# Will this change to a Trainium2 kernel pass its check?

The kernel runs 3 model parts in a row (dcn, ernie, nllbd) on the 8 cores of one Trainium2 chip. It is written with Tile and Bass and kept as a source tree under src/, which a build step joins into one file. The check builds it, runs it in the instruction-level simulator with the race detector on, and compares the outputs with a reference. The source before the change passes.

## The change

~~~diff
--- a/src/common/consts.py
+++ b/src/common/consts.py
@@ -23,6 +23,7 @@
     ident, ones, masks, swap = (kit.sb(n) for n in ("ident", "ones", "masks", "swap"))
     nc.gpsimd.memset(ones[:], 1.0)
     nc.gpsimd.memset(kit.sb("power")[:], -0.5)
+    nc.gpsimd.memset(kit.sb("fence")[:], 1.0)
     nc.gpsimd.affine_select(out=ident[:], in_=ones[:], pattern=[[-1, P]], compare_op=ALU.is_equal, fill=0.0, base=0, channel_multiplier=1)
     nc.gpsimd.memset(kit.sb("ones32")[:], 1.0)
     nc.gpsimd.tensor_copy(out=kit.sb("ident32")[:], in_=ident[:])
--- a/src/common/pipeline.py
+++ b/src/common/pipeline.py
@@ -12,7 +12,7 @@
         self.kit, self.total = kit, 0
         self.filled, self.emptied = (kit.tc.alloc_semaphore(name) for name in ("filled", "emptied"))
         self.steps = Steps(kit, "steps", kit.nc.vector)
-    def run(self, name: str, engine, fills, empty, tensors: list) -> None:
+    def run(self, name: str, engine, fills, empty, tensors: list, pieces: list = ()) -> None:
         done: dict = {}
         with self.kit.tc.tile_critical(name=name, done=done):
             count = 0
@@ -22,5 +22,7 @@
                 last.then_inc(self.filled, 1)
                 engine.wait_ge(self.filled, self.total)
                 empty(count - 1).then_inc(self.emptied, 1)
-            done[(self.emptied, count)] = tensors
+            for i, piece in enumerate(pieces[: count - 1]):
+                done[(self.emptied, i + 1)] = [piece]
+            done[(self.emptied, count)] = [*tensors, *pieces[count - 1 :]]
 
--- a/src/dcn/cross.py
+++ b/src/dcn/cross.py
@@ -3,16 +3,19 @@
 from src.dcn.plan import KO
 def sources(kit, layer: int) -> list:
     return [kit.sb("dcn.xT")] if layer == 0 else [kit.sb("dcn.x1T"), kit.sb("dcn.x1T.other")]
+def weights(kit, layer: int) -> list:
+    return [kit.sb(f"dcn.c0.{i}") for i in range(KO)] if layer == 0 else [kit.sb("dcn.c1.0")]
 def products(kit, layer: int) -> list:
-    weight, tiles = kit.sb(f"dcn.c{layer}.0"), sources(kit, layer)
+    tiles, ws = sources(kit, layer), weights(kit, layer)
     rhs = [tile[:, :, k, :] for tile in tiles for k in range(2 * KO // len(tiles))]
-    return [(lambda n, k=k: weight[:, k, n * P : (n + 1) * P], rhs[k]) for k in range(2 * KO)]
+    per = 2 * KO // len(ws)
+    return [(lambda n, k=k: ws[k // per][:, k % per, n * P : (n + 1) * P], rhs[k]) for k in range(2 * KO)]
 def start(kit, ring) -> list:
     tiles = banks(ring, KO)
     begin(kit, tiles, products(kit, 0), who=slice(0, 1))
     return tiles
 def run(kit, layer: int, tiles: list) -> None:
-    nc, weight = kit.nc, kit.sb(f"dcn.c{layer}.0")
+    nc = kit.nc
     first, out = kit.sb("dcn.firstT"), kit.sb(f"dcn.x{layer + 1}T")
     prev = first if layer == 0 else kit.sb("dcn.x1T")
     parts = [kit.sb("dcn.part", i) for i in range(len(tiles))]
@@ -28,7 +31,7 @@
             steps.need(products[j])
             last = nc.vector.tensor_tensor(out=out[:, :, n, :], in0=parts[i][:, j], in1=prev[:, :, n, :], op=ALU.add)
         return last
-    touched = [weight, *sources(kit, layer), first, out, kit.sb("dcn.cols"), *tiles, *parts]
+    touched = [*weights(kit, layer), *sources(kit, layer), first, out, kit.sb("dcn.cols"), *tiles, *parts]
     filling = fills(kit, tiles, products(kit, layer), starts=layer > 0, who=slice(None) if layer else slice(1, 2))
     kit.pipeline.run(f"dcn_c{layer}", nc.vector, filling, empty, unique(touched))
     if layer == 0:
--- a/src/dcn/deep.py
+++ b/src/dcn/deep.py
@@ -3,15 +3,14 @@
 from src.dcn.config import WHO
 from src.dcn.pairs import banks, begin, crossed, fills
 from src.dcn.plan import KH, KO
-def _relu(kit, name: str, tiles: list, filling, out, bias: str, sources: list) -> None:
+def _relu(kit, name: str, tiles: list, filling, outs: list, bias: str, sources: list) -> None:
     def empty(i: int):
         for j in range(2):
-            n = 2 * i + j
-            last = kit.nc.scalar.activation(out=out[:, :, n, :], in_=tiles[i][:, j], func=ACT.Relu, bias=kit.vec.col(bias, n), scale=1.0)
+            last = kit.nc.scalar.activation(out=outs[i][:, :, j, :], in_=tiles[i][:, j], func=ACT.Relu, bias=kit.vec.col(bias, 2 * i + j), scale=1.0)
         return last
-    kit.pipeline.run(name, kit.nc.scalar, filling, empty, [*sources, out, kit.sb("dcn.cols"), *tiles])
+    kit.pipeline.run(name, kit.nc.scalar, filling, empty, [*sources, kit.sb("dcn.cols"), *tiles], outs)
 def first(kit, ring) -> None:
-    xT, out = kit.sb("dcn.xT"), kit.sb("dcn.h1T")
+    xT, outs = kit.sb("dcn.xT"), [kit.sb(f"dcn.h1T.{i}") for i in range(KH // 2)]
     weights = [kit.sb(f"dcn.d1.{half}") for half in range(2)]
     tiles = banks(ring, KH)
     def filling():
@@ -19,35 +18,38 @@
             w, n0 = weights[i // 2], 2 * (i % 2)
             terms = [(lambda n, k=k: w[:, k, (n0 + n) * P : (n0 + n + 1) * P], xT[:, :, k, :]) for k in range(KD)]
             yield from fills(kit, [tile], terms)
-    _relu(kit, "dcn_d1", tiles, filling(), out, "dcn_b_d1", [xT, *weights])
-    kit.net.swap_pairs("dcn.h1T.other", crossed(out))
-def _second(kit, part: int) -> list:
-    w, hidden = kit.sb(f"dcn.d2.{part}"), kit.sb(("dcn.h1T", "dcn.h1T.other")[part])
-    return [(lambda n, k=k: w[:, k, n * P : (n + 1) * P], hidden[:, :, k, :]) for k in range(KH)]
+    _relu(kit, "dcn_d1", tiles, filling(), outs, "dcn_b_d1", [xT, *weights])
+    for half in range(2):
+        pieces = [crossed(outs[2 * half + i], slice(2 * i, 2 * i + 2)) for i in range(2)]
+        kit.net.swap_pairs(f"dcn.h1T.other.{half}", [piece for both in pieces for piece in both])
+def _second(kit, part: int, blocks=range(KH)) -> list:
+    w = kit.sb(f"dcn.d2.{part}")
+    hidden = lambda k: kit.sb(f"dcn.h1T.{k // 2}")[:, :, k % 2] if part == 0 else kit.sb(f"dcn.h1T.other.{k // 4}")[:, :, k % 4]
+    return [(lambda n, k=k: w[:, k, n * P : (n + 1) * P], hidden(k)) for k in blocks]
 def start_second(kit, ring) -> list:
     tiles = banks(ring, KO)
     begin(kit, tiles, _second(kit, 0))
     return tiles
 def second(kit, tiles: list) -> None:
-    touched = [kit.sb("dcn.h1T.other"), kit.sb("dcn.d2.1")]
-    _relu(kit, "dcn_d2", tiles, fills(kit, tiles, _second(kit, 1), starts=False), kit.sb("dcn.h2T"), "dcn_b_d2", touched)
+    half = KH // 2
+    begin(kit, tiles, _second(kit, 1, range(half)), starts=False)
+    outs = [kit.sb(f"dcn.h2T.{i}") for i in range(KO // 2)]
+    filling = fills(kit, tiles, _second(kit, 1, range(half, KH)), starts=False, by_bank=True)
+    _relu(kit, "dcn_d2", tiles, filling, outs, "dcn_b_d2", [kit.sb("dcn.h1T.other.1"), kit.sb("dcn.d2.1")])
 def last(kit, ring) -> list:
-    nc, h2T, out = kit.nc, kit.sb("dcn.h2T"), kit.sb("dcn.sum.out")
-    own = []
-    for who in reversed(range(WHO)):
-        for half in range(2):
-            cols = slice(half * HALF, (half + 1) * HALF)
-            ps = ring.next((P, HALF), F32)
-            pairs = [(h2T[:, who, k, :], kit.sb(f"dcn.d3.{half}")[:, k, :]) for k in range(KO)]
-            if who:
-                accumulate(nc, ps[:], pairs)
-                copy = nc.vector.tensor_copy if half else nc.scalar.copy
-                copy(out=out[:, cols], in_=ps[:])
-            else:
-                rows = [kit.vec.row(name, half * HALF, HALF) for name in ("dcn_b_n", "dcn_b_d3")]
-                accumulate(nc, ps[:], [(kit.sb("ones")[:1, :], row) for row in rows] + pairs, last=False)
-                own.append(ps)
-        if who:
-            kit.net.swap_pairs("dcn.sum.in", [(lambda landing: landing, out[:])])
+    nc, out = kit.nc, kit.sb("dcn.sum.out")
+    halves = [slice(half * HALF, (half + 1) * HALF) for half in range(2)]
+    pairs = lambda who, half: [(kit.sb(f"dcn.h2T.{k // 2}")[:, who, k % 2, :], kit.sb(f"dcn.d3.{half}")[:, k, :]) for k in range(KO)]
+    own = [ring.next((P, HALF), F32) for _ in halves]
+    for ps, cols in zip(own, halves):
+        accumulate(nc, ps[:], [(kit.sb("ones")[:2, :], kit.sb("dcn.two")[:, cols])], last=False)
+    for half, cols in enumerate(halves):
+        ps = ring.next((P, HALF), F32)
+        accumulate(nc, ps[:], pairs(1, half))
+        copy = nc.vector.tensor_copy if half else nc.scalar.copy
+        copy(out=out[:, cols], in_=ps[:])
+    kit.net.swap_pairs("dcn.sum.in", [(lambda landing: landing, out[:])])
+    for half, ps in enumerate(own):
+        accumulate(nc, ps[:], pairs(0, half), first=False, last=False)
     return own
 
--- a/src/dcn/pairs.py
+++ b/src/dcn/pairs.py
@@ -2,17 +2,19 @@
 from src.dcn.config import TOKENS, WHO
 def banks(ring, n_tiles: int) -> list:
     return [ring.next((P, 2, WHO, TOKENS), F32) for _ in range(n_tiles // 2)]
-def fills(kit, tiles: list, terms: list, starts: bool = True, stops: bool = True, who: slice = slice(None)):
-    for t, (weight, rhs) in enumerate(terms):
-        for n in range(2 * len(tiles)):
-            begins, ends = t == 0 and n % 2 == 0, t == len(terms) - 1 and n % 2 == 1
-            out = tiles[n // 2][:, n % 2, who, :]
-            mm = kit.nc.tensor.matmul(out, lhsT=weight(n), rhs=rhs[:, who, :], start=starts and begins, stop=stops and ends)
-            if stops and ends:
-                yield mm
-def begin(kit, tiles: list, terms: list, who: slice = slice(None)) -> None:
-    for _ in fills(kit, tiles, terms, stops=False, who=who):
+def fills(kit, tiles: list, terms: list, starts: bool = True, stops: bool = True, who: slice = slice(None), by_bank: bool = False):
+    blocks = [range(2 * i, 2 * i + 2) for i in range(len(tiles))] if by_bank else [range(2 * len(tiles))]
+    for some in blocks:
+        for t, (weight, rhs) in enumerate(terms):
+            for n in some:
+                begins, ends = t == 0 and n % 2 == 0, t == len(terms) - 1 and n % 2 == 1
+                out = tiles[n // 2][:, n % 2, who, :]
+                mm = kit.nc.tensor.matmul(out, lhsT=weight(n), rhs=rhs[:, who, :], start=starts and begins, stop=stops and ends)
+                if stops and ends:
+                    yield mm
+def begin(kit, tiles: list, terms: list, who: slice = slice(None), starts: bool = True) -> None:
+    for _ in fills(kit, tiles, terms, starts, stops=False, who=who):
         pass
-def crossed(src) -> list:
-    return [(lambda out, to=1 - who: out[:, to], src[:, who]) for who in range(WHO)]
+def crossed(src, at: slice = slice(None)) -> list:
+    return [(lambda out, to=1 - who: out[:, to, at], src[:, who]) for who in range(WHO)]
 
--- a/src/dcn/plan.py
+++ b/src/dcn/plan.py
@@ -7,18 +7,21 @@
 KO, KH = OWN // P, HIDDEN // P
 GROUPS = [
     Group("dcn.cols", {"dcn_b_c0": OWN, "dcn_b_d1": HIDDEN, "dcn_b_c1": OWN, "dcn_b_d2": OWN}, "dcn.in", "dcn.in", "dcn.c1"),
-    Group("dcn.rows", dict.fromkeys(("dcn_b_c2", "dcn_b_n", "dcn_b_d3"), D), "dcn.in", "", "dcn.c2"),
+    Group("dcn.rows", {"dcn_b_c2": D}, "dcn.in", "", "dcn.c2"),
 ]
 WEIGHTS = {"c0": (KD, OWN, "c0"), "d1": (KD, HIDDEN, "d1"), "c1": (KD, OWN, "c1"), "d2": (2 * KH, OWN, "c1"), "c2": (KD, D, "c2"), "d3": (KO, D, "d3")}
 def pieces(name: str) -> list[tuple[str, int, int]]:
     k_tiles, columns, _ = WEIGHTS[name]
+    if name == "c0":
+        return [(f"dcn.c0.{i}", 2 * i, 0) for i in range(k_tiles // 2)]
     if name == "d3":
         return [(f"dcn.d3.{i}", 0, i * HALF) for i in range(2)]
     return [(f"dcn.{name}.{i}", k, c) for i, (k, c) in enumerate((k, c) for k in range(0, k_tiles, KD) for c in range(0, columns, HALF))]
 def slots() -> list[Slot]:
     out = []
     for name, (k_tiles, _, stage) in WEIGHTS.items():
-        out += [Slot(slot, (P, min(k_tiles, KD), HALF), BF16, "dcn.in", f"dcn.{stage}") for slot, _, _ in pieces(name)]
+        deep = 2 if name == "c0" else min(k_tiles, KD)
+        out += [Slot(slot, (P, deep, HALF), BF16, "dcn.in", f"dcn.{stage}") for slot, _, _ in pieces(name)]
     return out + [
         Slot("dcn.x", (P, D), BF16, "dcn.in", "dcn.c2"),
         Slot("dcn.x.other", (P, D), BF16, "dcn.in", "dcn.in"),
@@ -27,8 +30,9 @@
         Slot("dcn.x1T", (P, WHO, KO, TOKENS), BF16, "dcn.c0", "dcn.c1"),
         Slot("dcn.x2T", (P, WHO, KO, TOKENS), BF16, "dcn.c1", "dcn.c2"),
         Slot("dcn.part", (P, 2, WHO, TOKENS), F32, "dcn.c0", "dcn.c1", copies=2),
-        Slot("dcn.h1T", (P, WHO, KH, TOKENS), BF16, "dcn.d1", "dcn.d2"),
-        Slot("dcn.h2T", (P, WHO, KO, TOKENS), BF16, "dcn.c1", "dcn.d3"),
+        *(Slot(f"dcn.h1T.{i}", (P, WHO, 2, TOKENS), BF16, "dcn.d1", "dcn.c1") for i in range(KH // 2)),
+        *(Slot(f"dcn.h2T.{i}", (P, WHO, 2, TOKENS), BF16, "dcn.c1", "dcn.d3") for i in range(KO // 2)),
+        Slot("dcn.two", (2, D), BF16, "dcn.in", "dcn.d3"),
         Slot("dcn.sum.out", (P, D), BF16, "dcn.d3", "dcn.c2"),
         Slot("dcn.x3", (P, D), F32, "dcn.c2", "dcn.c2"),
         Slot("dcn.gain", (P, D), BF16, "dcn.d1", "dcn.c2"),
@@ -40,7 +44,7 @@
 def landings(born: str) -> list[Slot]:
     return [
         Slot("dcn.x1T.other", (P, WHO, KO, TOKENS), BF16, born, "dcn.c1"),
-        Slot("dcn.h1T.other", (P, WHO, KH, TOKENS), BF16, born, "dcn.c1"),
+        *(Slot(f"dcn.h1T.other.{i}", (P, WHO, KH // 2, TOKENS), BF16, born, "dcn.c1") for i in range(2)),
         Slot("dcn.x2T.other", (P, KO, TOKENS), BF16, born, "dcn.c2"),
         Slot("dcn.sum.in", (P, D), BF16, born, "dcn.c2"),
     ]
@@ -50,7 +54,8 @@
         def source(kit):
             cols = kit.ins[f"dcn_w_{name}"][:, column : column + HALF]
             if name in ("c0", "d1", "d3"):
-                return cols.rearrange("(k p) n -> p k n", p=P)
+                blocks = cols.rearrange("(k p) n -> p k n", p=P)
+                return blocks[:, first_k : first_k + 2, :] if name == "c0" else blocks
             which = kit.parity if half == 0 else 1 - kit.parity
             halves = cols.rearrange("(h k p) n -> p h k n", h=2, p=P)
             return halves[:, bass.ds(which, 1), :, :].rearrange("p h k n -> p (h k) n")
@@ -61,6 +66,7 @@
     return Load(slot, tuple((lambda tile, h=h: tile[:, h * half : (h + 1) * half, :], rows(h)) for h in range(2)))
 def loads() -> dict[str, list[Load]]:
     gain = whole("dcn.gain", lambda kit: kit.ins["dcn_g_n"].partition_broadcast(P))
-    out = {"cols": [GROUPS[0].load()], "rows": [GROUPS[1].load(), gain]}
+    two = [(lambda tile, i=i: tile[i : i + 1, :], lambda kit, i=i: kit.ins[("dcn_b_n", "dcn_b_d3")[i]].unsqueeze(0)) for i in range(2)]
+    out = {"cols": [GROUPS[0].load()], "two": [Load("dcn.two", tuple(two))], "rows": [GROUPS[1].load(), gain]}
     return out | {name: [_piece(name, *piece) for piece in pieces(name)] for name in WEIGHTS}
 
--- a/src/dcn/tail.py
+++ b/src/dcn/tail.py
@@ -32,10 +32,12 @@
     for cols in HALVES:
         x3 = kit.sb("dcn.x3")[:, cols]
         kit.nc.vector.scalar_tensor_tensor(out=x3, in0=x3, scalar=mean, in1=kit.sb("dcn.gain")[:, cols], op0=ALU.subtract, op1=ALU.mult)
+def total(kit, sums) -> None:
+    for cols, ps in zip(HALVES, sums):
+        accumulate(kit.nc, ps[:], [(kit.sb("ident")[:], kit.sb("dcn.sum.in")[:, cols])], first=False)
 def finish(kit, sums) -> None:
-    nc, x3, y, ident = kit.nc, kit.sb("dcn.x3"), kit.sb("dcn.y"), kit.sb("ident")
+    nc, x3, y = kit.nc, kit.sb("dcn.x3"), kit.sb("dcn.y")
     for half, (cols, ps) in enumerate(zip(HALVES, sums)):
-        accumulate(nc, ps[:], [(ident[:], kit.sb("dcn.sum.in")[:, cols])], first=False)
         nc.vector.scalar_tensor_tensor(out=y[:, cols], in0=x3[:, cols], scalar=kit.sb("dcn.rstd")[:], in1=ps[:], op0=ALU.mult, op1=ALU.add)
         junk, total = kit.sb("ernie.junk", half)[:], kit.sb("ernie.ss")[:, half : half + 1]
         if half:
--- a/src/ernie/enter.py
+++ b/src/ernie/enter.py
@@ -25,14 +25,17 @@
     root(kit, ss[:, 0:1], P)
     yield DVE, 0.4, yT[:]
     gain(FIRST)
-    rstd = yield from spread(kit, ring, ss[:, 0:1], kit.sb("ernie.diag")[:], kit.sb("perm32")[:])
     for part in range(PARTS):
+        if part < 2:
+            some = (FIRST, REST)[part]
+            rstd = yield from spread(kit, ring, ss[:, 0:1], kit.sb("ernie.diag")[:, some], kit.sb("perm32")[:, some])
         if part == 1:
             yield DVE, 0.8, yT[:]
             gain(REST)
         yield DVE, 0.4, rstd[:]
         cols = slice(part * SHARE, (part + 1) * SHARE)
-        over = rstd[:, cols].unsqueeze(1).broadcast_to([P, KD, SHARE])
+        at = slice(cols.start - some.start, cols.stop - some.start)
+        over = rstd[:, at].unsqueeze(1).broadcast_to([P, KD, SHARE])
         nc.vector.tensor_tensor(out=kit.sb(f"ernie.hT.{'abc'[part]}")[:], in0=gained[:, :, cols], in1=over, op=ALU.mult)
         if part == 0:
             yield POOL, 0.1, kit.sb("ernie.hT.a")[:]
--- a/src/plan.py
+++ b/src/plan.py
@@ -38,7 +38,7 @@
     held = lambda event, *groups: [replace(load, after=event) for group in groups for load in group]
     return [
         *d["c0"], *d["cols"],
-        *held("dcn.x", d["d1"][:1]), *d["d1"][1:], *d["d2"][:1], *d["c1"], *d["d2"][1:], *d["d3"], *d["rows"][:1], *d["c2"], *d["rows"][1:],
+        *held("dcn.x", d["d1"][:1]), *d["d1"][1:], *d["d2"][:1], *d["c1"], *d["two"], *d["d2"][1:], *d["d3"], *d["rows"][:1], *d["c2"], *d["rows"][1:],
         *e["cols"], *e["rope"], *n["vectors"][:1], *n["vectors"][2:], *e["heads"], *n["memory"],
         *held("ernie.hT.all.a", e["out"], n["vectors"][1:2], e["up"], e["down"]),
         *held("ernie.h2T.all.a", n["narrow"], n["out"]),
--- a/src/schedule.py
+++ b/src/schedule.py
@@ -5,6 +5,7 @@
 from src.common.mm import warm
 from src.common.vectors import Vectors
 from src.common.model import PE, POOL
+from src.common.norms import root
 from src.common.weave import AFTER, Chain, weave
 from src.dcn import cross, deep, pairs, tail
 from src.dcn import enter as dcn_enter
@@ -72,10 +73,12 @@
     kit.enter("dcn.d3")
     sums = deep.last(kit, kit.ring(4, 4))
     kit.enter("dcn.c2")
+    root(kit, kit.sb("fence")[:1, 1:2], 1)
     tail.cross(kit, kit.ring(0, 4))
+    tail.total(kit, sums)
     tail.norm(kit)
     rope.double(kit)
-    warm(kit, 44)
+    warm(kit, 40)
     kit.vec.turn("ernie.cols", kit.ring(3, 1))
     kit.model.reset()
     tail.finish(kit, sums)
~~~

## Review

The diff writes kit.sb("fence") in src/common/consts.py and reads its column 1 through root in src/schedule.py, but no hunk declares a slot of that name. Where is fence declared and used, how is root defined, and where is accumulate defined, which the src/dcn/deep.py hunk now calls with first=False and last=False?

~~~text
$ grep -rnE 'fence|def root|def accumulate|ernie\.diag|perm32|"power"|def spread|swap_pairs|class Arena|def sb\(|def enter|def ring' src
src/ernie/plan.py:75:        Slot("ernie.diag", (P, MINE), F32, "ernie.norm", "ernie.norm"),
src/ernie/enter.py:28:    rstd = yield from spread(kit, ring, ss[:, 0:1], kit.sb("ernie.diag")[:], kit.sb("perm32")[:])
src/nllbd/leave.py:14:    kit.nc.gpsimd.memset(kit.sb("fence")[:], 0.0)
src/schedule.py:36:            kit.outputs["out1.c"].finish(fence=True)
src/dcn/cross.py:35:        kit.net.swap_pairs("dcn.x1T.other", crossed(out))
src/dcn/cross.py:37:        kit.net.swap_pairs("dcn.x2T.other", [(lambda landing: landing, out[:, 1])])
src/dcn/deep.py:23:    kit.net.swap_pairs("dcn.h1T.other", crossed(out))
src/dcn/deep.py:51:            kit.net.swap_pairs("dcn.sum.in", [(lambda landing: landing, out[:])])
src/common/mm.py:6:def accumulate(nc, out, pairs, first: bool = True, last: bool = True):
src/common/kit.py:31:    def enter(self, stage: str) -> None:
src/common/outputs.py:22:    def finish(self, fence: bool = False) -> None:
src/common/outputs.py:26:        if fence:
src/common/outputs.py:27:            kit.nc.gpsimd.memset(kit.sb("fence")[:], 0.0)
src/common/arena.py:70:class Arena:
src/common/arena.py:81:    def sb(self, name: str, copy: int = 0):
src/common/arena.py:94:    def ring(self, first: int, count: int, more: tuple = ()) -> Ring:
src/common/consts.py:14:        Slot("perm32", (P, ERNIE), F32, first, perm_last),
src/common/consts.py:15:        Slot("power", (P, 1), F32, first, last),
src/common/consts.py:18:        Slot("fence", (1, 8), F32, first, last),
src/common/consts.py:25:    nc.gpsimd.memset(kit.sb("power")[:], -0.5)
src/common/consts.py:40:        for name in ("perm", "perm32"):
src/common/exchange.py:30:        self.kit.nc.gpsimd.tensor_copy(out=self.kit.sb("fence")[:1, :1], in_=some[:1, :1])
src/common/exchange.py:37:            fence = kit.nc.gpsimd.memset(kit.sb("fence")[:], 0.0)
src/common/exchange.py:39:            kit.tc.add_manual_dep(fence.ins, inst.ins.name, sync, reason="sends behind a landed exchange")
src/common/exchange.py:69:    def swap_pairs(self, name: str, pieces: list) -> None:
src/common/norms.py:4:def root(kit, out, rows: int) -> None:
src/common/norms.py:5:    kit.nc.gpsimd.tensor_tensor(out=out, in0=out, in1=kit.sb("power")[:rows, :], op=ALU.pow)
src/common/norms.py:18:def spread(kit, ring, column, diag, eye):
~~~

That grep showed fence as a (1, 8) F32 slot at consts.py:18, root as an in-place Pool pow by power (norms.py:5), accumulate at mm.py:6, and zero memsets of fence at exchange.py:37, outputs.py:27 and leave.py:14. Following exchange.py:37 and the new swap_pairs calls: when is that memset issued, what does the fence read, and how does swap_pairs index its landings and semaphores?

~~~text
$ cat -n src/common/exchange.py | sed -n '1,80p'
1	from contextlib import contextmanager
2	from concourse import mybir
3	from concourse.libnrt import get_dma_mask_from_physical
4	from concourse.replica_groups import PhysicalAddress, logical_to_physical_core_id
5	from src.common.dims import CORES, GROUPS
6	from src.common.model import POOL
7	from src.common.weave import AFTER
8	ARM = mybir.EngineType.Pool
9	FIXED, RATE = 5.0, 0.11e6
10	ALL_ENGINES = 16
11	def address(arm, rank: int):
12	    logical = arm.logical - arm.logical % CORES + rank
13	    return PhysicalAddress.from_phys(logical_to_physical_core_id(logical, arm.node_id_4), node_id=arm.node_id_4)
14	def target(arm, rank: int) -> dict:
15	    pa = address(arm, rank)
16	    return {"pid": pa.pnc, "routing_id": pa.rid, "dma_engine_mask": get_dma_mask_from_physical(arm.pa.phys, pa.phys)}
17	def incoming(arm, rank: int) -> int:
18	    return get_dma_mask_from_physical(address(arm, rank).phys, arm.pa.phys).bit_count()
19	class Exchange:
20	    def __init__(self, kit, cc, landings: dict):
21	        self.kit, self.cc, self.landings = kit, cc, landings
22	        self.sem = dict(zip(landings, cc.sems, strict=True))
23	        self.rings_free = 0.0
24	        self.last = None
25	    def _touch(self, name: str) -> None:
26	        some = self.landings[name]
27	        while len(some.shape) > 2:
28	            some = some[:, 0]
29	        readers, self.kit.model.readers = self.kit.model.readers, {}
30	        self.kit.nc.gpsimd.tensor_copy(out=self.kit.sb("fence")[:1, :1], in_=some[:1, :1])
31	        self.kit.model.readers = readers
32	    def _read(self, name: str, inst) -> None:
33	        kit = self.kit
34	        self.last = None if self.last == name else self.last
35	        kit.event(name, inst)
36	        if name in kit.hooks:
37	            fence = kit.nc.gpsimd.memset(kit.sb("fence")[:], 0.0)
38	            sync = mybir.DependencyInfo(mybir.DependencyClass.Sync, mybir.DependencyReason.DATA)
39	            kit.tc.add_manual_dep(fence.ins, inst.ins.name, sync, reason="sends behind a landed exchange")
40	            for send in kit.hooks[name]:
41	                send()
42	    def _broadcast(self, name: str, src, **form) -> None:
43	        if name not in self.kit.exchanges and self.last:
44	            self._touch(self.last)
45	            self.last = None
46	        model, out, sem = self.kit.model, self.landings[name], self.sem[name]
47	        inc = self.cc.remote_dma_broadcast_einops(out, src, remote_sem=sem, **form)
48	        self.cc.wait_inc(sem, inc, acquire=[out])
49	        start = max(model.free[POOL], model.when_written(src))
50	        model.free[POOL] = start + 0.05
51	        nbytes = out.nbytes() / RATE
52	        if name in self.kit.exchanges:
53	            arrival = start + self.kit.exchanges[name] + 0.5 * max(0.0, self.rings_free - start)
54	        else:
55	            arrival = max(start, self.rings_free) + nbytes + FIXED
56	        self.rings_free = max(start, self.rings_free) + nbytes
57	        model.arrives(out, arrival)
58	        self.kit.flags.add(f"{name}.sent")
59	        if name in self.kit.exchanges:
60	            model.readers[out.tensor.name] = lambda inst: self._read(name, inst)
61	            self.last = name
62	    def gather(self, name: str, src, pattern: str, sizes=None) -> None:
63	        self._broadcast(name, src, repeat=pattern, sizes=sizes)
64	    def scatter(self, name: str, src, pattern: str, sizes=None) -> None:
65	        self._broadcast(name, src, rearrange=pattern, sizes=sizes)
66	    def landed(self, name: str):
67	        if f"{name}.sent" not in self.kit.flags:
68	            yield AFTER, f"{name}.sent"
69	    def swap_pairs(self, name: str, pieces: list) -> None:
70	        out, sem = self.landings[name], self.sem[name]
71	        for arm in self.kit.tc.SwitchCoreId([ARM]):
72	            for piece, src in pieces:
73	                self.cc.remote_dma(piece(out), src, remote_sem=sem, **target(arm, arm.logical % CORES ^ 1))
74	        self.cc.wait_inc(sem, ALL_ENGINES * len(pieces), acquire=[out])
75	    def to_first(self, name: str, piece, src) -> None:
76	        sem = self.sem[name]
77	        for arm in self.kit.tc.SwitchCoreId([ARM]):
78	            rank = arm.logical % CORES
79	            if rank:
80	                self.cc.remote_dma(piece(rank), src, remote_sem=sem, **target(arm, 0))
~~~

Exchange.py lines 32-39 zero all of fence when a landing named in kit.hooks is first read, and swap_pairs uses one semaphore per landing with 16 per piece. Following the src/schedule.py hunk: in what stage order do the DCN steps run, do any hooked exchanges come before the new root, and which rings does each stage take?

~~~text
$ cat -n src/schedule.py | sed -n '16,95p'
16	from src.nllbd import enter as nllbd_enter
17	from src.nllbd import leave as nllbd_leave
18	from src.nllbd import mlp as nllbd_mlp
19	OUTPUTS = {"out0": (4, SHARE), "out1.a": (1, SHARE // 2), "out1.e": (1, SHARE // 2), "out1.b": (1, SHARE), "out1.c": (1, SHARE)}
20	EXCHANGES = {
21	    "ernie.hT.all.a": 8.0, "ernie.osum.in.a": 6.0, "ernie.h2T.all.a": 5.2, "ernie.part.in.a": 5.2,
22	    "nllbd.in": 5.5, "nllbd.part.in.o": 4.8, "nllbd.x.all.o": 4.8, "nllbd.part.in.co": 4.8, "nllbd.x.all.co": 4.8,
23	    "nllbd.part.in.down": 4.4,
24	}
25	def run(tc, ins, outs) -> None:
26	    with tc.sbuf_pool(name="sbuf", bufs=1) as sbuf, tc.psum_pool(name="psum", bufs=1) as psum, tc.manual_schedule():
27	        kit = Kit(tc, ins, outs, sbuf, psum, plan.STAGES, plan.slots(), plan.loads())
28	        kit.vec = Vectors(kit, plan.GROUPS)
29	        landings = {name: kit.sb(name)[:] for name in plan.LANDINGS}
30	        landings |= {name: outputs.landing(kit, name, *sizes) for name, sizes in OUTPUTS.items()}
31	        with exchange.opened(kit, landings) as kit.net:
32	            dcn(kit)
33	            kit.exchanges, kit.outputs = EXCHANGES, make_outputs(kit)
34	            weave(kit, chains(kit))
35	            kit.enter("end.fill")
36	            kit.outputs["out1.c"].finish(fence=True)
37	            nllbd_leave.finish(kit)
38	        kit.enter("end")
39	        print("MODEL", kit.model.trace_log)
40	        print("LOG", kit.model.free[PE], [(n, round(t, 1)) for n, t in kit.log])
41	def make_outputs(kit) -> dict:
42	    y0, ya, yb, yc = (kit.sb(name) for name in ("dcn.y", "ernie.y.a", "ernie.y.b", "ernie.y.c"))
43	    half, out = SHARE // 2, lambda name, *args, **more: outputs.Output(kit, name, *args, **more)
44	    every = [
45	        out("out0", y0[:], 0, 0, blocks=4, pieces=4),
46	        out("out1.a", ya[:], 1, 0, part=(1, 2)),
47	        out("out1.e", yb[:half, :], 1, 0, part=(0, 2)),
48	        out("out1.b", yb[half:, :], 1, 1),
49	        out("out1.c", yc[:], 1, 2),
50	    ]
51	    return {o.name: o for o in every}
52	def dcn(kit) -> None:
53	    consts.make(kit)
54	    dcn_enter.load(kit)
55	    kit.enter("dcn.in")
56	    warm(kit, 76)
57	    turns = kit.ring(2, 4)
58	    dcn_enter.turned(kit, turns, 0)
59	    kit.enter("dcn.c0")
60	    tiles = cross.start(kit, kit.ring(0, 2))
61	    dcn_enter.turned(kit, turns, 1)
62	    dcn_enter.own_channels(kit)
63	    kit.vec.turn("dcn.cols", kit.ring(6, 1))
64	    cross.run(kit, 0, tiles)
65	    kit.enter("dcn.d1")
66	    deep.first(kit, kit.ring(2, 4))
67	    kit.enter("dcn.d2")
68	    sums = deep.start_second(kit, kit.ring(2, 2))
69	    kit.enter("dcn.c1")
70	    cross.run(kit, 1, pairs.banks(kit.ring(0, 2), 4))
71	    deep.second(kit, sums)
72	    kit.enter("dcn.d3")
73	    sums = deep.last(kit, kit.ring(4, 4))
74	    kit.enter("dcn.c2")
75	    tail.cross(kit, kit.ring(0, 4))
76	    tail.norm(kit)
77	    rope.double(kit)
78	    warm(kit, 44)
79	    kit.vec.turn("ernie.cols", kit.ring(3, 1))
80	    kit.model.reset()
81	    tail.finish(kit, sums)
82	def long_chain(kit):
83	    high, stage, landed = kit.ring(6, 2), kit.stage, kit.net.landed
84	    y0, y1a = kit.outputs["out0"], kit.outputs["out1.a"]
85	    kit.hooks = {
86	        "ernie.hT.all.a": [lambda: ernie_enter.gather(kit, 1)],
87	        "ernie.osum.in.a": [lambda: ernie_enter.gather(kit, 2)],
88	        "ernie.h2T.all.a": [lambda: y0.send(1)],
89	        "nllbd.in": [lambda: y0.send(1)],
90	        "nllbd.part.in.o": [y1a.own],
91	        "nllbd.x.all.co": [y0.finish, y1a.finish],
92	    }
93	    yield from stage("ernie.norm", ernie_enter.run(kit, kit.ring(0, 4)))
94	    yield from rope.tables(kit, kit.ring(2, 2))
95	    yield PE, 0.2
~~~

Schedule.py showed dcn running before kit.hooks is set at line 85, and deep.last taking kit.ring(4, 4) at line 73 with warm at line 78 after it. The diff now takes the two own banks first, leaving their groups open across tail.cross. From accumulate in src/common/mm.py: what start and stop flags result, and which bank does warm write?

~~~text
$ cat -n src/common/mm.py | sed -n '1,40p'
1	from src.common.dims import F32, P
2	from src.common.model import FAST, LEAST, PE, Emptied
3	WARM_BANK, DUMMY = 5, 128
4	def busy(count: int, columns: int) -> float:
5	    return count * max(LEAST, columns * FAST)
6	def accumulate(nc, out, pairs, first: bool = True, last: bool = True):
7	    done, pairs = [], list(pairs)
8	    for i, (lhsT, rhs) in enumerate(pairs):
9	        done.append(nc.tensor.matmul(out, lhsT=lhsT, rhs=rhs, start=first and i == 0, stop=last and i == len(pairs) - 1))
10	    return done[0]
11	def in_units(nc, ps, out, pairs, columns: int, unit: float = 0.6, first: bool = True, last: bool = True):
12	    pairs = list(pairs)
13	    step = max(1, round(unit / busy(1, columns)))
14	    for a in range(0, len(pairs), step):
15	        part = pairs[a : a + step]
16	        yield PE, busy(len(part), columns), *([Emptied(ps)] if a == 0 and first else []), part[0][1], part[-1][1], part[0][0]
17	        accumulate(nc, out, part, first and a == 0, last and a + step >= len(pairs))
18	def turn(kit, ps, src, rows: int) -> None:
19	    kit.nc.tensor.transpose(out=ps, in_=src, identity=kit.sb("ident")[:rows, :rows])
20	def token_major(kit, ps, lhsT, k_tiles: int, weight, rows=()):
21	    nc, ones = kit.nc, kit.sb("ones")
22	    tokens = ps.shape[0]
23	    pairs = [(ones[:1, :tokens], row) for row in rows] + [(lhsT(k), weight(k)) for k in range(k_tiles)]
24	    return accumulate(nc, ps, pairs)
25	def warm(kit, count: int = 1) -> None:
26	    if count > 0:
27	        some = kit.sb("warm")
28	        ps = kit.arena.bank(WARM_BANK, (P, DUMMY), F32, "ps_warm")
29	        kit.model.for_nobody = True
30	        accumulate(kit.nc, ps[:], [(some[:, :P], some[:, :DUMMY])] * count)
31	        kit.model.for_nobody = False
~~~

The grep pointed to Arena, sb and ring in src/common/arena.py lines 70 to 94. The diff changes the slot sizes of dcn.c0, dcn.h1T and dcn.h2T, the last stage of dcn.h1T and the order of ring.next. How does the arena place slots against each other, and how does the ring hand out banks?

~~~text
$ cat -n src/common/arena.py | sed -n '28,107p'
28	def place(slots: list[Slot], stages: list[Stage], margins=MARGINS[-1]) -> tuple[dict[str, int], int]:
29	    near, far = margins
30	    at = {s.name: (i, s) for i, s in enumerate(stages)}
31	    life = {}
32	    for s in slots:
33	        (a, born), (b, dies) = at[s.born], at[s.dies]
34	        assert s.name not in life and born.start <= dies.end, s.name
35	        life[s.name] = (a, born, b, dies)
36	    def before(x, y) -> bool:
37	        (_, _, end, dies), (start, born, _, _) = x, y
38	        if dies.chain == born.chain:
39	            return end < start and dies.end + near <= born.start
40	        return dies.end + far <= born.start
41	    def apart(x, y) -> bool:
42	        return before(x, y) or before(y, x)
43	    done: list[tuple[int, int, tuple]] = []
44	    offsets = {}
45	    for slot in sorted(slots, key=lambda s: (-s.nbytes, life[s.name][0], life[s.name][2])):
46	        mine = life[slot.name]
47	        busy = sorted((lo, hi) for lo, hi, other in done if not apart(mine, other))
48	        start = 0
49	        for lo, hi in busy:
50	            if start + slot.nbytes <= lo:
51	                break
52	            start = max(start, hi)
53	        offsets[slot.name] = start
54	        done.append((start, start + slot.nbytes, mine))
55	    return offsets, max(hi for _, hi, _ in done)
56	class Ring:
57	    def __init__(self, arena: "Arena", first: int, count: int, more: tuple = ()):
58	        assert first + count <= BANKS
59	        self.arena, self.banks, self.count, self.turn = arena, [*range(first, first + count), *more], count + len(more), 0
60	    def next(self, shape, dtype, name: str = "ps"):
61	        nbytes = size_of(dtype)
62	        for d in shape[1:]:
63	            nbytes *= d
64	        wide = -(-nbytes // BANK)
65	        if self.turn % self.count + wide > self.count:
66	            self.turn = 0
67	        bank = self.banks[self.turn % self.count]
68	        self.turn = (self.turn + wide) % self.count
69	        return self.arena.bank(bank, shape, dtype, name)
70	class Arena:
71	    def __init__(self, sbuf, psum, slots: list[Slot], stages: list[Stage], limit: int):
72	        self.sbuf, self.psum = sbuf, psum
73	        self.slots = {s.name: s for s in slots}
74	        for margins in MARGINS:
75	            self.offsets, self.total = place(slots, stages, margins)
76	            if self.total <= limit:
77	                break
78	        assert self.total <= limit, f"the plan takes {self.total} bytes of a partition, {limit} are there"
79	        self.tiles: dict[tuple[str, int], object] = {}
80	        self.bank_of: dict[str, int] = {}
81	    def sb(self, name: str, copy: int = 0):
82	        slot = self.slots[name]
83	        copy %= slot.copies
84	        if (name, copy) not in self.tiles:
85	            offset = self.offsets[name] + copy * slot.stride
86	            tile = self.sbuf.tile(list(slot.shape), slot.dtype, offset=offset, name=f"{name.replace('.', '_')}_{copy}")
87	            self.tiles[name, copy] = tile
88	        return self.tiles[name, copy]
89	    def bank(self, bank: int, shape, dtype, name: str):
90	        assert shape[0] <= P
91	        tile = self.psum.tile(list(shape), dtype, offset=bank * BANK, name=name)
92	        self.bank_of[tile[:].tensor.name] = bank
93	        return tile
94	    def ring(self, first: int, count: int, more: tuple = ()) -> Ring:
95	        return Ring(self, first, count, more)
~~~

Mm.py line 3 sets WARM_BANK to 5 and line 28 takes it; the arena's ring walks banks upward, so ring(4, 4) likely gives own banks 4 and 5, both still to be read by tail.finish when warm(kit, 40) runs. What do the docs say Tile does when a new tile at an explicit offset overlaps a tile that has later readers?

~~~text
$ grep -rnE 'overlap|released|deadlock|use.after|stale|tile_critical|manual_schedule' docs
(library or docs, not printed)
~~~

Docs/SKILL.md lines 167-168 pointed to pool.tile(..., offset=N) and tile_critical in programming-models/02-tile.md, without giving the overlap rule. What does that page say of two tiles at one explicit offset, of an old tile read later, and of done maps with several counts of one semaphore?

~~~text
$ grep -rnE 'offset|overlap|releas|deadlock|done=|done\[|done map|`done`|manual_schedule' docs/trainium-docs/programming-models/02-tile.md
(library or docs, not printed)
~~~

The Tile page, line 48, says of tiles placed with offset= that the first write of one waits for the last use of the tiles written there before it. Under manual_schedule, warm on bank 5 would then wait for finish's read of own[1]. Which engine evacuates vec.turn, and what do HALF, OWN, D and FIRST, REST equal?

~~~text
$ grep -rnE 'def turn|def row|def col\b|\.turn\(|^(HALF|OWN|D|KD|P|WHO|TOKENS|HIDDEN|FIRST|REST|PARTS|SHARE|MINE|ERNIE|FIRST, REST|BANK|BANKS|MARGINS).*=|dcn_b_|"dcn\.(d1|d2|c1|d3|c2)":' src
src/main.py:6:        **{f"dcn_b_{n}": ("hbm",) for n in ("c0", "c1", "d1", "d2")},
src/ernie/config.py:3:PARTS = 3
src/ernie/config.py:4:MINE = PARTS * SHARE
src/ernie/config.py:5:TOKENS = CORES * MINE
src/ernie/config.py:8:DIM = 128
src/ernie/config.py:9:HIDDEN = 384
src/ernie/rope.py:27:def turn_pairs(kit, ring, raw, out, cols, name: str, turn: int):
src/ernie/enter.py:6:FIRST, REST = slice(0, SHARE), slice(SHARE, MINE)
src/ernie/attention.py:30:    def turned(i: int, block: int, head: int, probs):
src/nllbd/config.py:1:TOKENS = 96
src/nllbd/config.py:5:DIM = 64
src/nllbd/config.py:6:HIDDEN = 512
src/nllbd/columns.py:9:PAIRS = P // 2
src/nllbd/memory.py:5:def turned(kit, ring):
src/schedule.py:63:    kit.vec.turn("dcn.cols", kit.ring(6, 1))
src/schedule.py:79:    kit.vec.turn("ernie.cols", kit.ring(3, 1))
src/schedule.py:96:    kit.vec.turn("nllbd.turned", kit.ring(7, 1))
src/schedule.py:103:    kit.vec.turn("nllbd.norms", high)
src/dcn/cross.py:23:            n, bias = 2 * i + j, kit.vec.col(f"dcn_b_c{layer}", 2 * i + j)
src/dcn/config.py:1:TOKENS = 128
src/dcn/config.py:3:HIDDEN = 1024
src/dcn/config.py:4:OWN = 512
src/dcn/config.py:5:WHO = 2
src/dcn/tail.py:21:        token_major(kit, ps, x2T, 2 * KO, lambda k: w[:, k, within], [kit.vec.row("dcn_b_c2", quarter * n, n)])
src/dcn/plan.py:9:    Group("dcn.cols", {"dcn_b_c0": OWN, "dcn_b_d1": HIDDEN, "dcn_b_c1": OWN, "dcn_b_d2": OWN}, "dcn.in", "dcn.in", "dcn.c1"),
src/dcn/plan.py:10:    Group("dcn.rows", dict.fromkeys(("dcn_b_c2", "dcn_b_n", "dcn_b_d3"), D), "dcn.in", "", "dcn.c2"),
src/dcn/plan.py:49:    def rows(half: int):
src/dcn/enter.py:13:def turned(kit, ring, who: int) -> None:
src/dcn/deep.py:22:    _relu(kit, "dcn_d1", tiles, filling(), out, "dcn_b_d1", [xT, *weights])
src/dcn/deep.py:33:    _relu(kit, "dcn_d2", tiles, fills(kit, tiles, _second(kit, 1), starts=False), kit.sb("dcn.h2T"), "dcn_b_d2", touched)
src/dcn/deep.py:47:                rows = [kit.vec.row(name, half * HALF, HALF) for name in ("dcn_b_n", "dcn_b_d3")]
src/common/model.py:3:PE, SCALAR, DVE, POOL = "PE", "SCALAR", "DVE", "POOL"
src/common/mm.py:18:def turn(kit, ps, src, rows: int) -> None:
src/common/arena.py:4:MARGINS = ((16.0, 20.0), (12.0, 15.0), (8.0, 15.0), (5.0, 12.0), (1.0, 10.0))
src/common/dims.py:2:P = 128
src/common/dims.py:5:SHARE = 32
src/common/dims.py:7:D = 1024
src/common/dims.py:8:KD = D // P
src/common/dims.py:9:BANK = 2048
src/common/dims.py:10:BANKS = 8
(50 lines in all)
~~~

The schedule calls kit.vec.turn("ernie.cols", kit.ring(3, 1)) on line 79, between warm and tail.finish, and Vectors is imported from src.common.vectors in the diff's schedule context. Which engine reads the turned PSUM tile there, and does that instruction stand ahead of the reads of own[1] in finish?

~~~text
$ cat -n src/common/vectors.py | sed -n '1,60p'
1	from dataclasses import dataclass
2	from src.common.arena import Slot
3	from src.common.dims import BF16, F32, P
4	from src.common.stream import Load
5	@dataclass(frozen=True)
6	class Group:
7	    name: str
8	    vectors: dict
9	    born: str
10	    turned: str
11	    dies: str
12	    @property
13	    def unit(self) -> int:
14	        return P if self.turned else 1
15	    @property
16	    def at(self) -> dict[str, int]:
17	        places, place = {}, 0
18	        for name, length in self.vectors.items():
19	            places[name] = place
20	            place += length // self.unit
21	        return places
22	    @property
23	    def size(self) -> int:
24	        return sum(self.vectors.values()) // self.unit
25	    def slots(self) -> list[Slot]:
26	        if not self.turned:
27	            return [Slot(self.name, (1, self.size), BF16, self.born, self.dies)]
28	        raw = Slot(f"{self.name}.raw", (self.size, P), BF16, self.born, self.turned)
29	        return [raw, Slot(self.name, (P, self.size), F32, self.turned, self.dies)]
30	    def load(self) -> Load:
31	        def part(name: str):
32	            a, n = self.at[name], self.vectors[name] // self.unit
33	            if self.turned:
34	                return lambda tile: tile[a : a + n, :], lambda kit: kit.ins[name].rearrange("(k p) -> k p", p=P)
35	            return lambda tile: tile[:, a : a + n], lambda kit: kit.ins[name].unsqueeze(0)
36	        return Load(f"{self.name}.raw" if self.turned else self.name, tuple(part(name) for name in self.vectors))
37	class Vectors:
38	    def __init__(self, kit, groups: list[Group]):
39	        self.kit, self.groups = kit, {g.name: g for g in groups}
40	        self.home = {name: g for g in groups for name in g.vectors}
41	    def turn(self, group: str, ring) -> None:
42	        kit, n = self.kit, self.groups[group].size
43	        ps = ring.next((P, n), BF16)
44	        kit.nc.tensor.transpose(out=ps[:], in_=kit.sb(f"{group}.raw")[:], identity=kit.sb("ident")[:n, :n])
45	        kit.nc.vector.tensor_copy(out=kit.sb(group)[:], in_=ps[:])
46	    def col(self, name: str, k: int):
47	        group = self.home[name]
48	        i = group.at[name] + k
49	        return self.kit.sb(group.name)[:, i : i + 1]
50	    def cols(self, name: str, count: int, tokens: int):
51	        group = self.home[name]
52	        a = group.at[name]
53	        return self.kit.sb(group.name)[:, a : a + count].unsqueeze(2).broadcast_to([P, count, tokens])
54	    def row(self, name: str, start: int, width: int):
55	        group = self.home[name]
56	        a = group.at[name] + start
57	        return self.kit.sb(group.name)[:, a : a + width]
~~~

The src/dcn/tail.py hunk moves the accumulate of dcn.sum.in out of finish into total, so finish should hold no matmul of its own in front of its reads. Which engines and tiles do the existing cross, norm and finish use, and in what order?

~~~text
$ cat -n src/dcn/tail.py | sed -n '1,60p'
1	from concourse import bass
2	from src.common.dims import ACT, ALU, F32, HALF, P
3	from src.common.mm import accumulate, token_major
4	from src.common.norms import bn, bn_end
5	from src.common.weave import straight
6	from src.dcn.config import EPS
7	from src.dcn.plan import KO
8	HALVES = [slice(half * HALF, (half + 1) * HALF) for half in range(2)]
9	def cross(kit, ring) -> None:
10	    nc, x, x3, n = kit.nc, kit.sb("dcn.x"), kit.sb("dcn.x3"), HALF // 2
11	    own, other = kit.sb("dcn.x2T")[:, 0], kit.sb("dcn.x2T.other")
12	    x2T = lambda k: own[:, k, :] if k < KO else other[:, k - KO, :]
13	    back = ring.next((P, 2, KO, P), F32)
14	    products = [ring.next((P, 2, n), F32) for _ in HALVES]
15	    for k in range(KO):
16	        accumulate(nc, back[:, 0, k, :], [(x2T(k), kit.sb("ident")[:])])
17	    for quarter in range(4):
18	        half, part = divmod(quarter, 2)
19	        cols, within = slice(quarter * n, (quarter + 1) * n), slice(part * n, (part + 1) * n)
20	        ps, w = products[quarter % 2][:, half, :], kit.sb(f"dcn.c2.{half}")
21	        token_major(kit, ps, x2T, 2 * KO, lambda k: w[:, k, within], [kit.vec.row("dcn_b_c2", quarter * n, n)])
22	        nc.vector.tensor_tensor(out=x3[:, cols], in0=ps, in1=x[:, cols], op=ALU.mult)
23	        if quarter == 0:
24	            for k in range(KO):
25	                accumulate(nc, back[:, 1, k, :], [(x2T(KO + k), kit.sb("ident")[:])])
26	        which = kit.parity_dve if half == 0 else 1 - kit.parity_dve
27	        turned = back[:, bass.ds(which, 1), 2 * part : 2 * part + 2, :].rearrange("p h a b -> p (h a b)")
28	        nc.vector.tensor_tensor(out=x3[:, cols], in0=x3[:, cols], in1=turned, op=ALU.add)
29	        bn(kit, x3, P, "dcn", quarter, 4)
30	def norm(kit) -> None:
31	    mean, _ = straight(bn_end(kit, P, "dcn", EPS, kit.sb("dcn.stat")[:]))
32	    for cols in HALVES:
33	        x3 = kit.sb("dcn.x3")[:, cols]
34	        kit.nc.vector.scalar_tensor_tensor(out=x3, in0=x3, scalar=mean, in1=kit.sb("dcn.gain")[:, cols], op0=ALU.subtract, op1=ALU.mult)
35	def finish(kit, sums) -> None:
36	    nc, x3, y, ident = kit.nc, kit.sb("dcn.x3"), kit.sb("dcn.y"), kit.sb("ident")
37	    for half, (cols, ps) in enumerate(zip(HALVES, sums)):
38	        accumulate(nc, ps[:], [(ident[:], kit.sb("dcn.sum.in")[:, cols])], first=False)
39	        nc.vector.scalar_tensor_tensor(out=y[:, cols], in0=x3[:, cols], scalar=kit.sb("dcn.rstd")[:], in1=ps[:], op0=ALU.mult, op1=ALU.add)
40	        junk, total = kit.sb("ernie.junk", half)[:], kit.sb("ernie.ss")[:, half : half + 1]
41	        if half:
42	            nc.vector.scalar_tensor_tensor(out=junk, in0=y[:, cols], scalar=1.0, in1=y[:, cols], op0=ALU.mult, op1=ALU.mult, accum_out=total)
43	        else:
44	            nc.scalar.activation(out=junk, in_=y[:, cols], func=ACT.Square, accum_out=total)
~~~

Vectors.py line 45 showed the copy of turn on nc.vector, and schedule.py lines 79-81 put finish, whose nc.vector reads of the sums are at tail.py line 39, after it, so warm and turn on nc.tensor would stand before a release that waits for finish. The grep for HALF, OWN and D did not show HALF. How does the library treat the overlap: a wait, a reported cycle, or another rejection?

~~~text
$ grep -rnE '[Dd]eadlock|[Cc]ycle (in|of|between|detected)|cyclic|circular|overlapping tile|tile_offset|release_inst =|after (it was |its )?release' lib/concourse
(library or docs, not printed)
~~~

The ring's bank numbers depend on the width of a (P, HALF) F32 tile, and HALF is imported from src.common.dims by tail.py line 2. What is HALF, and which places in src take bank 5 through WARM_BANK or a ring?

~~~text
$ grep -rnE 'HALF.*= |WARM_BANK|\bwarm\(|arena\.bank\(|manual_schedule|kit\.ring\(' src
src/schedule.py:26:    with tc.sbuf_pool(name="sbuf", bufs=1) as sbuf, tc.psum_pool(name="psum", bufs=1) as psum, tc.manual_schedule():
src/schedule.py:56:    warm(kit, 76)
src/schedule.py:57:    turns = kit.ring(2, 4)
src/schedule.py:60:    tiles = cross.start(kit, kit.ring(0, 2))
src/schedule.py:63:    kit.vec.turn("dcn.cols", kit.ring(6, 1))
src/schedule.py:66:    deep.first(kit, kit.ring(2, 4))
src/schedule.py:68:    sums = deep.start_second(kit, kit.ring(2, 2))
src/schedule.py:70:    cross.run(kit, 1, pairs.banks(kit.ring(0, 2), 4))
src/schedule.py:73:    sums = deep.last(kit, kit.ring(4, 4))
src/schedule.py:75:    tail.cross(kit, kit.ring(0, 4))
src/schedule.py:78:    warm(kit, 44)
src/schedule.py:79:    kit.vec.turn("ernie.cols", kit.ring(3, 1))
src/schedule.py:83:    high, stage, landed = kit.ring(6, 2), kit.stage, kit.net.landed
src/schedule.py:93:    yield from stage("ernie.norm", ernie_enter.run(kit, kit.ring(0, 4)))
src/schedule.py:94:    yield from rope.tables(kit, kit.ring(2, 2))
src/schedule.py:96:    kit.vec.turn("nllbd.turned", kit.ring(7, 1))
src/schedule.py:97:    yield from stage("nllbd.mem", memory.turned(kit, kit.ring(0, 2)))
src/schedule.py:130:    every = (norm_chain(kit, kit.ring(5, 1)), long_chain(kit), attention_chain(kit, kit.ring(0, 3)), light_chain(kit, kit.ring(3, 2)))
src/schedule.py:156:    rings = kit.ring(0, 2), kit.ring(2, 1), kit.ring(2, 1)
src/common/mm.py:3:WARM_BANK, DUMMY = 5, 128
src/common/mm.py:25:def warm(kit, count: int = 1) -> None:
src/common/mm.py:28:        ps = kit.arena.bank(WARM_BANK, (P, DUMMY), F32, "ps_warm")
src/common/arena.py:69:        return self.arena.bank(bank, shape, dtype, name)
src/common/dims.py:11:HALF = 512
src/common/weave.py:50:        warm(kit, int(min(room / (DUMMY * FAST), missing / DUMMY + 1)))
~~~

The last result gave HALF as 512 (dims.py:11) and listed WARM_BANK only in mm.py lines 3 and 28; by lib/concourse/tile_scheduler.py, lines 129-146, a scheduling frame that finds something stuck for good ends in a DeadlockException, unless its on_deadlock hook raises an exception of its own. Other hazards stay open: early done counts, slot lifetimes after the split, fence through root, the second spread. Does the check stop on the bank 5 cycle?

## Verdict

1. The change reverses bank order in deep.last. A (P, 512) F32 tile takes 512*4 = 2048 bytes, one BANK, so ring(4, 4) gave banks 4 and 5 to the who=1 tiles and 6 and 7 to own. Now own gets 4 and 5 (arena.py:60-69).
2. Before, the bank 5 tile was copied into dcn.sum.out inside deep.last, before warm. Now own[1] on bank 5 lives until nc.vector reads it in tail.finish (tail.py:39).
3. warm(kit, 40) stands before finish and opens ps_warm on bank 5 (mm.py:3, 28). Tile makes its first write wait for the last use of the earlier tile on those bytes, here finish's read of own[1].
4. kit.vec.turn("ernie.cols") follows warm: nc.tensor transposes, then nc.vector copies (vectors.py:44-45). manual_schedule without engines (schedule.py:26) keeps the written order on each engine.
5. The cycle: warm waits for finish's vector read; that read stands behind turn's vector copy; the copy waits for the transpose; the transpose stands behind warm. Moving the last sum into total does not break it.
6. Fence is set to 1.0, and hooks are filled only after dcn (schedule.py:85), so root likely gives 1.0. The early done counts are likely sound. Slot lifetimes after the split and the second spread were not read and stay open. The cycle weighs most: the scheduler likely refuses it as a deadlock.

Forecast: deadlock.

## The check

~~~text
tile_stack_dcn_ernie_nllbd.py: 43 modules, 2006 lines
E   concourse.bass_interp.DeadlockException: Deadlock detected!
E   Tile ps_warm_7020 (needed by I-7021, InstMatmult from src/common/model.py:112) is waiting for a slot of tag 'offset=10240 bytes=2048 bufs=1 align_bytes=32' of pool 'psum' (bufs=1); all of that tag's slots are held by ps_6392.
E   If the tiles on a line above must be live at the same time, raise bufs= for their tag or give some of them another tag.
E   If tiles on the same bytes must be live at the same time, give one of them other bytes, for example with offset= or a larger ring window.
Core 0 deadlocked waiting for tile slot ps_warm_7020 (space=PSUM, bytes=262144, tag=Some("offset=10240 bytes=2048 bufs=1 align_bytes=32_psum_98")) in I-7021
(cores stuck: [0]; every core's waits and its program are in check.log)
1 failed
~~~

## Finding the cause

The check stopped as a build deadlock: ps_warm_7020 waits for offset 10240, and 10240/2048 is bank 5, held by ps_6392. Starting from that name in check.log: does the dump show which instruction still has to release ps_6392, and what it waits for?

~~~text
$ grep -rnE 'ps_6392|ps_warm_7020' check.log
31569:Core 0 deadlocked waiting for tile slot ps_warm_7020 (space=PSUM, bytes=262144, tag=Some("offset=10240 bytes=2048 bufs=1 align_bytes=32_psum_98")) in instruction I-7021
54846:E   Tile ps_warm_7020 (needed by I-7021, InstMatmult from src/common/model.py:112) is waiting for a slot of tag 'offset=10240 bytes=2048 bufs=1 align_bytes=32' of pool 'psum' (bufs=1); all of that tag's slots are held by ps_6392.
~~~

The message alone does not say which line made ps_6392, though the bank fits own[1] of deep.last. What do the changed lines of src/dcn/deep.py look like exactly, and is there any further ring.next in that file that takes a bank for a (P, HALF) tile?

~~~text
$ grep -rnE 'ring\.next|halves|HALF|own' src/dcn/deep.py
1:from src.common.dims import ACT, F32, HALF, KD, P
41:    halves = [slice(half * HALF, (half + 1) * HALF) for half in range(2)]
43:    own = [ring.next((P, HALF), F32) for _ in halves]
44:    for ps, cols in zip(own, halves):
46:    for half, cols in enumerate(halves):
47:        ps = ring.next((P, HALF), F32)
52:    for half, ps in enumerate(own):
54:    return own
~~~

The src/ernie/enter.py hunk calls spread twice with slices of diag and perm32, and norms.py line 18, where the first grep found spread, was not read. If the bank cycle is cured, does spread take a fresh PSUM tile and fit narrower diag and eye arguments?

~~~text
$ cat -n src/common/norms.py | sed -n '1,40p'
1	from src.common.dims import ACT, ALU, BF16, D, F32, HALF, KD, P
2	from src.common.mm import accumulate, busy, turn
3	from src.common.model import DVE, PE, POOL, SCALAR, Emptied
4	def root(kit, out, rows: int) -> None:
5	    kit.nc.gpsimd.tensor_tensor(out=out, in0=out, in1=kit.sb("power")[:rows, :], op=ALU.pow)
6	def bn(kit, x, rows: int, layer: str, part: int, parts: int = 2):
7	    n = D // parts
8	    return kit.nc.vector.bn_stats(out=kit.sb(f"{layer}.stat")[:rows, part, :], in_=x[:rows, part * n : (part + 1) * n])
9	def bn_end(kit, rows: int, layer: str, eps: float, stats):
10	    nc = kit.nc
11	    mv, rstd = (kit.sb(f"{layer}.{n}") for n in ("mv", "rstd"))
12	    yield DVE, 0.4, stats
13	    nc.vector.bn_aggr(out=mv[:rows, :], in_=stats)
14	    nc.vector.tensor_scalar(out=rstd[:rows, :], in0=mv[:rows, 1:2], scalar1=eps, scalar2=None, op0=ALU.add)
15	    yield POOL, 0.6, rstd[:rows, :]
16	    root(kit, rstd[:rows, :], rows)
17	    return mv[:rows, 0:1], rstd[:rows, :]
18	def spread(kit, ring, column, diag, eye):
19	    nc, (rows, tokens) = kit.nc, eye.shape
20	    yield DVE, 0.2, column
21	    nc.vector.tensor_scalar(out=diag, in0=eye, scalar1=column, scalar2=None, op0=ALU.mult)
22	    ps = ring.next((P, tokens), F32)
23	    yield PE, busy(4, tokens), Emptied(ps), diag
24	    accumulate(nc, ps[:], [(kit.sb("ones32")[:rows, :], diag)])
25	    return ps
26	def normed_turn(kit, ring, halves: list, rows: int, mean, rstd, h, gain: str, out, bias: str):
27	    nc = kit.nc
28	    for half, x in enumerate(halves):
29	        yield DVE, 0.5, x, rstd
30	        to = h[:rows, half * HALF : (half + 1) * HALF].rearrange("t (r d) -> t r d", d=P)
31	        nc.vector.tensor_scalar(out=to, in0=x, scalar1=mean, scalar2=rstd, op0=ALU.subtract, op1=ALU.mult)
32	    for k0 in (0, KD // 2):
33	        ps = ring.next((P, KD // 2, rows), BF16)
34	        yield PE, busy(4, rows), Emptied(ps), h[:rows, k0 * P : (k0 + 4) * P]
35	        for k in range(k0, k0 + KD // 2):
36	            turn(kit, ps[:, k - k0, :], h[:rows, k * P : (k + 1) * P], rows)
37	        for k in range(k0, k0 + KD // 2):
38	            scale, shift = kit.vec.col(gain, k), kit.vec.col(bias, k)
39	            yield (DVE if k % 2 else SCALAR), 0.4, ps[:]
40	            if k % 2:
~~~

The check's output showed I-7021, an InstMatmult, waiting for the bank 5 slot; the lines matching ps_6392 did not show which instruction must release it. Deep.py lines 43 and 47 hold the file's (P, HALF) takes, and norms.py lines 18-25 showed spread fitting narrow slices. Does the kernel pass once own lies on banks 6 and 7?

The message names ps_warm_7020 waiting for PSUM offset 10240, which is 5*2048, bank 5, held by ps_6392, likely own[1] of deep.last. The change set it off at src/dcn/deep.py line 43: own is taken from ring(4, 4) before the who=1 tiles, so it gets banks 4 and 5 and not 6 and 7. The bank stays live until the vector read in tail.finish. The warm call ahead of finish opens bank 5 (WARM_BANK, mm.py:3) and waits for that read. On nc.tensor, the transpose of vec.turn stands behind warm; on nc.vector, turn's copy of that transpose stands ahead of the read. Written order is kept, so the wait closes a cycle. Taking the two who=1 tiles first returns own to banks 6 and 7; matmul order stays unchanged.

~~~diff
--- a/src/dcn/deep.py
+++ b/src/dcn/deep.py
@@ -40,11 +40,11 @@
     nc, out = kit.nc, kit.sb("dcn.sum.out")
     halves = [slice(half * HALF, (half + 1) * HALF) for half in range(2)]
     pairs = lambda who, half: [(kit.sb(f"dcn.h2T.{k // 2}")[:, who, k % 2, :], kit.sb(f"dcn.d3.{half}")[:, k, :]) for k in range(KO)]
-    own = [ring.next((P, HALF), F32) for _ in halves]
+    swapped, own = ([ring.next((P, HALF), F32) for _ in halves] for _ in range(2))
     for ps, cols in zip(own, halves):
         accumulate(nc, ps[:], [(kit.sb("ones")[:2, :], kit.sb("dcn.two")[:, cols])], last=False)
     for half, cols in enumerate(halves):
-        ps = ring.next((P, HALF), F32)
+        ps = swapped[half]
         accumulate(nc, ps[:], pairs(1, half))
         copy = nc.vector.tensor_copy if half else nc.scalar.copy
         copy(out=out[:, cols], in_=ps[:])
~~~

The build should order the kernel: the bank 5 tile is then the who=1 half that nc.vector copies inside deep.last, before warm, so the slot is released in time. The kernel likely passes with the early bias matmuls and the split swaps kept; slot lifetimes and early done counts remain less certain.

~~~text
tile_stack_dcn_ernie_nllbd.py: 43 modules, 2006 lines
Relative error of output 0 in the simulator: 3.301e-03
Relative error of output 1 in the simulator: 4.540e-03
Relative error of output 2 in the simulator: 5.675e-03
1 passed
~~~

The fix was run again with one part left out at a time (lines of the changed kernel):
- src/dcn/deep.py:43: needed; without it: E   NameError: name 'swapped' is not defined
- src/dcn/deep.py:47: not needed, the check passes without it.

What is left of the fix, which passes:

~~~diff
--- a/src/dcn/deep.py
+++ b/src/dcn/deep.py
@@ -40,7 +40,7 @@
     nc, out = kit.nc, kit.sb("dcn.sum.out")
     halves = [slice(half * HALF, (half + 1) * HALF) for half in range(2)]
     pairs = lambda who, half: [(kit.sb(f"dcn.h2T.{k // 2}")[:, who, k % 2, :], kit.sb(f"dcn.d3.{half}")[:, k, :]) for k in range(KO)]
-    own = [ring.next((P, HALF), F32) for _ in halves]
+    swapped, own = ([ring.next((P, HALF), F32) for _ in halves] for _ in range(2))
     for ps, cols in zip(own, halves):
         accumulate(nc, ps[:], [(kit.sb("ones")[:2, :], kit.sb("dcn.two")[:, cols])], last=False)
     for half, cols in enumerate(halves):
~~~

## Why

The change made deep.last take the own tiles first from ring(4, 4), so own[1] landed on bank 5, where warm opens ps_warm (WARM_BANK, src/common/mm.py:3). The build stopped with ps_warm_7020 waiting for PSUM offset 10240, 5*2048, held by ps_6392, by the source own[1]. There, the vector read of own[1] in tail.finish stands behind vec.turn's vector copy, which needs a transpose that stands behind warm. The message names the slot and its holder; no run isolates the vec.turn link. Changing src/dcn/deep.py:43 alone, which puts own on banks 6 and 7, made the check pass.

In these runs, own[1] kept on warm's bank until a vector read behind warm and vec.turn deadlocked the build, while own on banks 6 and 7, with the bank 5 half copied out before warm, passed.

Read before the verdict: src/common/exchange.py:1-80, src/schedule.py:16-95, src/common/mm.py:1-40, src/common/arena.py:28-107, src/common/vectors.py:1-60, src/dcn/tail.py:1-60.
